# Will this change to a Trainium2 kernel pass its check?

The kernel runs 3 model parts in a row (pythia1b, helium, granmoe) on the 8 cores of one Trainium2 chip. It is written with Tile and Bass and kept as a source tree under src/, which a build step joins into one file. The check builds it, runs it in the instruction-level simulator with the race detector on, and compares the outputs with a reference. The source before the change passes.

## The change

~~~diff
--- a/src/common/exchange.py
+++ b/src/common/exchange.py
@@ -47,7 +47,6 @@
 def all_sent(k):
     for name in k.ports:
         k.hold(k.pool, sent(k, name))
-    k.pool.wait_ge(k.beacon_sent, len(k.beacons))
 def _engines(rank):
     return ALL_ENGINES if rank < CORES // 2 else 8
 def arrival(k, name):
@@ -68,25 +67,4 @@
     _send(k, name, every, mine, after, repeat="R p f -> S p R f")
 def row_transfer(piece, rows):
     return lambda rank: rows[:, rank * OWN : (rank + 1) * OWN], piece
-def beacon(k, name, *after):
-    sems = [k.tc.alloc_semaphore(f"beacon_{name}_{r}") for r in range(CORES)]
-    if not hasattr(k, "beacons"):
-        k.beacons, k.beacon_sent = [], k.tc.alloc_semaphore("beacon_sent")
-    k.beacons.append(sems)
-    for arm in k.pool.switch_core_id(n=NODE_CORES):
-        rank = arm.logical % CORES
-        root = PhysicalAddress.from_phys(logical_to_physical_core_id(arm.logical - rank))
-        mask = get_dma_mask_from_physical(arm.pa.phys, root.phys)
-        mask &= -mask
-        for mark in after:
-            k.pool.wait_ge(mark.sem, mark.value)
-        k.pool.remote_sem_update(sems[rank], k.beacon_sent, root.pnc, root.rid, mask)
-        if rank:
-            for r in range(CORES):
-                k.pool.sem_inc(sems[r], 1)
-def record(k, *which):
-    for sems in [k.beacons[w] for w in which]:
-        for r in (4, 0, 1, 5, 2, 6, 3, 7):
-            k.sp.wait_ge(sems[r], 1)
-            k.done("sp", k.sp.nop())
 
--- a/src/granmoe/body.py
+++ b/src/granmoe/body.py
@@ -1,7 +1,5 @@
-from src.common import exchange
 from src.common.fold import to_rows
 from src.common.kit import take
-from src.common.shapes import LATE
 from src.granmoe import attend, finish, project
 from src.helium import body as h_body
 from src.helium import finish as h_finish
@@ -12,7 +10,6 @@
     k.act.preload_act_table_set("natural_log_exp_and_others")
     late, lane_0 = second.down_late(k, (0, 1, 2, 3)), h_finish.fold_on_dve(k, 0)
     squared = project.inputs(k, 6)
-    exchange.beacon(k, "xready", k.x_ready)
     take(lane_1)
     h_body.send_lane(k, 1)
     project.root(k, 7, squared)
@@ -21,7 +18,6 @@
     project.keep(k, 5, projected)
     scored = attend.scores(k, 4)
     powers = attend.powers(k, 4, attend.top(k, 4, scored))
-    exchange.beacon(k, "scored", scored)
     take(late)
     k.late_parts = k.now("act")
     take(lane_0)
@@ -33,6 +29,6 @@
     k.part_z = attend.output(k, 4, mixed)
     finish.residual(k, 6)
 def late_rows(k):
-    folded = p_finish.fold_late(k, 5)
-    (k.piece_late,) = to_rows(k, k.a["own_late"], [(slice(0, LATE), k.a["piece_late"])], 7, ("act",), folded)
+    p_finish.open_late(k, (5, 7))
+    k.pieces_late = p_finish.rows_late(k, (5, 7))
 
--- a/src/granmoe/finish.py
+++ b/src/granmoe/finish.py
@@ -1,6 +1,5 @@
 from src.common.exchange import arrival
 from src.common.kit import ALU
-from src.common.warm import warm
 from src.common.shapes import CORES, P
 from src.granmoe.config import PADDED, RESIDUAL
 def residual(k, bank):
@@ -12,7 +11,6 @@
     k.hold(k.dve, k.done("pe", last))
     k.release(bank, k.done("dve", k.dve.tensor_copy(k.a["g_rows"].rearrange("p (q j) -> p j q", j=2), out)))
 def fold(k, bank):
-    warm(k, 16, bank)
     out = k.a.f32(bank, P, 256)
     k.pe.matmul(out, k.a["ident"], k.a["g_part"], start=True, stop=False)
     k.hold(k.pe, arrival(k, "z"))
--- a/src/granmoe/prepare.py
+++ b/src/granmoe/prepare.py
@@ -6,6 +6,8 @@
 from src.pythia1b.plan import GAIN_G
 GROUP = 3
 def constants(k):
+    k.settle("pool", k.pool.memset(k.a["pick_biases"], 1.0))
+    k.pool.memset(k.a["pick_biases"][0:1, :], 0.0)
     parity, pick = k.a["parity"], k.a["pick_new"]
     k.settle("pool", k.pool.memset(parity, 0.0))
     k.settle("pool", k.pool.memset(parity[0:64, :, 0, :], 1.0))
--- a/src/pythia1b/finish.py
+++ b/src/pythia1b/finish.py
@@ -1,14 +1,13 @@
 from src.common.exchange import arrival
-from src.common.fold import add_parts, sum_parts
+from src.common.fold import sum_parts
 from src.common.kit import ALU, take
-from src.common.shapes import EARLY, HALF, LATE, OWN, P
+from src.common.shapes import CORES, EARLY, HALF, LATE, P
 from src.pythia1b.plan import B_OUT
 ROWS_OF = {
     "b": ((1, slice(64, 128), 0), (2, slice(0, 128), 64)),
     "early": ((0, slice(0, 128), 0),),
-    "late": ((1, slice(0, 64), 0),),
 }
-WIDTH = {"b": HALF, "early": EARLY, "late": LATE}
+WIDTH = {"b": HALF, "early": EARLY}
 def residual(k, part, bank):
     k.bank(bank)
     k.hold(k.pe, k.small["rest"].now())
@@ -16,7 +15,7 @@
     for step in steps:
         j, n, rows, at = step
         x = k.a["x_own"][rows, n, :].rearrange("p (q j) -> p j q", j=2)[:, j, :]
-        tokens, last = out[:, j, at : at + rows.stop - rows.start], step == steps[-1] and part != "late"
+        tokens, last = out[:, j, at : at + rows.stop - rows.start], step == steps[-1]
         inst = k.pe.matmul(tokens, x, k.a["ident"][rows, rows], start=step == steps[0], stop=last, skip_group_check=True)
     return k.done("pe", inst)
 def _add(k, part, lane, bank, parts, opened):
@@ -34,14 +33,23 @@
     k.hold(k.dve, arrival(k, "part_early"))
     take(sum_parts(k, k.a["recv_early"]))
     return [_add(k, "early", j, bank, k.a["fold_tmp"][:, 0, j * EARLY : (j + 1) * EARLY], opened) for j in range(2)][-1]
-def fold_late(k, bank):
-    residual(k, "late", bank)
+def open_late(k, banks):
+    for j, bank in enumerate(banks):
+        k.bank(bank)
+        out, lane = k.a.f32(bank, LATE, P), lambda rows: rows.rearrange("p (q j) -> p j q", j=2)[:, j, :]
+        k.pe.matmul(out, k.a["ident"][:LATE, :LATE], lane(k.a["x_own"][:LATE, 1, :]), start=True, stop=False, skip_group_check=True)
+        k.pe.matmul(out, k.a["pick_biases"][:, :LATE], lane(k.a["rows_out"]), start=False, stop=False, skip_group_check=True)
+def rows_late(k, banks):
     k.hold(k.pe, arrival(k, "part_late"))
-    out = k.a.f32(bank, P, 2 * LATE)
-    k.hold(k.dve, add_parts(k, out, k.a["recv_late"]))
-    for j in range(2):
-        bias = k.a["bias"][:, B_OUT + j : B_OUT + j + 1]
-        mark = k.done("dve", k.dve.tensor_scalar(k.a["own_late"][:, j, :], out[:, j * LATE : (j + 1) * LATE], bias, None, ALU.add))
-    k.release(bank, mark)
-    return mark
+    marks = []
+    for j, (bank, engine) in enumerate(zip(banks, ("act", "dve"))):
+        for r in range(CORES):
+            parts = k.a["recv_late"][:, r, j * LATE : (j + 1) * LATE]
+            last = k.pe.matmul(k.a.f32(bank, LATE, P), parts, k.a["ident"], start=False, stop=r == CORES - 1, skip_group_check=True)
+        on, copy = (k.dve, k.dve.tensor_copy) if engine == "dve" else (k.act, k.act.copy)
+        k.hold(on, k.done("pe", last))
+        piece = k.a["piece_late"].rearrange("p (q j) -> p j q", j=2)[:, j, :]
+        marks.append(k.done(engine, copy(piece, k.a.f32(bank, LATE, P))))
+        k.release(bank, marks[-1])
+    return marks
 
--- a/src/pythia1b/plan.py
+++ b/src/pythia1b/plan.py
@@ -34,7 +34,6 @@
     ("recv_late", "w1", 42496, (P, 8, 2 * LATE), BF16, "hdown", "decode"),
     ("own_b", "const", 4096, (P, 2, HALF), BF16, "down_b", "decode"),
     ("own_early", "const", 4864, (P, 2, EARLY), BF16, "hdown", "decode"),
-    ("own_late", "const", 5376, (P, 2, LATE), BF16, "decode", "decode"),
     ("fold_tmp", "act", 12288, (P, 2, 2 * EARLY), F32, "down_b", "decode"),
     ("piece_b", "act", 67712, (96, 2, OWN), BF16, "gate_up", "hdown"),
     ("piece_early", "w1", 37376, (P, OWN), BF16, "hdown", "decode"),
@@ -47,7 +46,8 @@
     ("rows_rms", "const", 6144, (12, OWN), BF16, "front", "front"),
     ("rows_qk", "const", 352, (2, OWN), BF16, "front", "front"),
     ("rows_up", "act", 18432, (1, 1024), BF16, "front", "front"),
-    ("rows_out", "act", 20480, (3, OWN), BF16, "front", "front"),
+    ("rows_out", "act", 68736, (3, OWN), BF16, "front", "decode"),
+    ("pick_biases", "act", 69248, (3, P), BF16, "front", "decode"),
     ("bias", "const", 928, (P, 20), F32, "front", "final"),
     ("stats", "const", 1024, (P, 2, 4, 6), F32, "front", "front"),
     ("moments", "const", 1312, (P, 2, 2), F32, "front", "front"),
--- a/src/schedule.py
+++ b/src/schedule.py
@@ -19,7 +19,6 @@
         layer_three(k)
         section.finish("x w_v w_q w_k h_a h_m", k.up_done)
         section.finish("w_gate h_up_lo h_up_hi", k.gate_up_done)
-        exchange.record(k, 0, 1, 2, 3)
         store.rows_landed(k, section, "rows_b", sent(k, "part_h1"))
         section.finish("rows_early", k.piece_early)
         section.finish("rows_h0 rows_h1", *k.pieces_h)
@@ -28,8 +27,6 @@
         with k.open(rows) as section:
             store.rows_landed(k, section, rows)
         out(k)
-    with k.open("dbg", ends=("sp",)):
-        exchange.record(k, 4)
     with k.open("final"):
         g_finish.fold(k, 1)
         exchange.all_sent(k)
@@ -74,22 +71,19 @@
     jobs = [row_transfer(k.a["piece_b"][:, n, :], k.a["rows_b"][:, n]) for n in range(2)]
     exchange.to_root(k, [exchange.Job("rows_b", jobs, (*k.pieces_b, gated))])
     exchange.gather(k, "x", k.a["send_x"], k.a["recv_x"], k.shared, gated)
-    exchange.beacon(k, "xsend")
     h_body.early_rows(k)
     take(h_body.down_lane(k, 0))
     h_body.send_lane(k, 0)
     exchange.to_root(k, [exchange.Job("rows_early", [row_transfer(k.a["piece_early"], k.a["rows_early"])], (k.piece_early,))])
     prepare.sort_values(k)
 def layer_three(k):
-    exchange.beacon(k, "arrx", arrival(k, "x"))
     lane_1 = h_body.down_lane(k, 1)
     take(lane_1, 2)
     g_body.decode(k, lane_1)
     second.send_late(k, k.late_parts, arrival(k, "gated"))
-    exchange.beacon(k, "late")
     g_body.late_rows(k)
     z = exchange.Job("z", [(lambda rank: k.a["recv_z"][:, rank, :], k.a["g_part"])], (k.part_z,), from_root=False)
     rows = [exchange.Job(f"rows_h{n}", [row_transfer(k.a["piece_h"][:, n, :], k.a[f"rows_h{n}"])], (k.pieces_h[n],)) for n in range(2)]
-    late = exchange.Job("rows_late", [row_transfer(k.a["piece_late"], k.a["rows_late"])], (k.piece_late,))
+    late = exchange.Job("rows_late", [row_transfer(k.a["piece_late"], k.a["rows_late"])], (*k.pieces_late,))
     exchange.to_root(k, [*rows, z, late])
 
~~~

## Review

The diff moves rows_out to act offset 68736 with life front to decode, adds pick_biases at 69248, and drops own_late. Which lines of src write or read rows_out, pick_biases, piece_late, recv_late, own_late and x_own, and which plan lines place them?

~~~text
$ grep -rnE 'rows_out|pick_biases|piece_late|recv_late|own_late|x_own|B_OUT|fold_late|late_rows|add_parts' src
src/schedule.py:90:    g_body.late_rows(k)
src/schedule.py:93:    late = exchange.Job("rows_late", [row_transfer(k.a["piece_late"], k.a["rows_late"])], (k.piece_late,))
src/common/vectors.py:4:from src.pythia1b.plan import B_DOWN, B_K, B_O, B_OUT, B_Q, B_UP, B_V
src/common/vectors.py:7:    "rows_up": (("b_up", 0),), "rows_out": (("b_v", 0), ("b_o", 1), ("b_down", 2)), "rows_qk": (("b_q", 0), ("b_k", 1)),
src/common/vectors.py:31:    k.small["rest"].mark(k.sp.dma_start(out=k.a["x_own"], in_=own))
src/common/vectors.py:52:    _transposed(k, "rows_out", 3, 2, out)
src/common/vectors.py:75:    k.done("pool", k.pool.tensor_tensor(bias[:, B_OUT:], bias[:, B_O:B_DOWN], bias[:, B_DOWN : B_DOWN + 2], ALU.add))
src/common/fold.py:3:def add_parts(k, out, recv):
src/pythia1b/plan.py:25:    ("x_own", "act", 66176, (P, 3, OWN), BF16, "front", "decode"),
src/pythia1b/plan.py:34:    ("recv_late", "w1", 42496, (P, 8, 2 * LATE), BF16, "hdown", "decode"),
src/pythia1b/plan.py:37:    ("own_late", "const", 5376, (P, 2, LATE), BF16, "decode", "decode"),
src/pythia1b/plan.py:41:    ("piece_late", "w1", 37888, (LATE, OWN), BF16, "decode", "decode"),
src/pythia1b/plan.py:50:    ("rows_out", "act", 20480, (3, OWN), BF16, "front", "front"),
src/pythia1b/plan.py:60:B_Q, B_K, B_V, B_O, B_DOWN, B_UP, B_OUT = 0, 2, 4, 6, 8, 10, 18
src/pythia1b/finish.py:2:from src.common.fold import add_parts, sum_parts
src/pythia1b/finish.py:5:from src.pythia1b.plan import B_OUT
src/pythia1b/finish.py:18:        x = k.a["x_own"][rows, n, :].rearrange("p (q j) -> p j q", j=2)[:, j, :]
src/pythia1b/finish.py:23:    bias, own = k.a["bias"][:, B_OUT + lane : B_OUT + lane + 1], k.a["own_" + part][:, lane, :]
src/pythia1b/finish.py:37:def fold_late(k, bank):
src/pythia1b/finish.py:41:    k.hold(k.dve, add_parts(k, out, k.a["recv_late"]))
src/pythia1b/finish.py:43:        bias = k.a["bias"][:, B_OUT + j : B_OUT + j + 1]
src/pythia1b/finish.py:44:        mark = k.done("dve", k.dve.tensor_scalar(k.a["own_late"][:, j, :], out[:, j * LATE : (j + 1) * LATE], bias, None, ALU.add))
src/pythia1b/second.py:40:def down_late(k, banks):
src/pythia1b/second.py:45:    exchange.scatter(k, "part_late", both_lanes(k.a["send_late"]), k.a["recv_late"], *after)
src/granmoe/body.py:13:    late, lane_0 = second.down_late(k, (0, 1, 2, 3)), h_finish.fold_on_dve(k, 0)
src/granmoe/body.py:35:def late_rows(k):
src/granmoe/body.py:36:    folded = p_finish.fold_late(k, 5)
src/granmoe/body.py:37:    (k.piece_late,) = to_rows(k, k.a["own_late"], [(slice(0, LATE), k.a["piece_late"])], 7, ("act",), folded)
src/helium/finish.py:2:from src.common.fold import add_parts, sum_parts
src/helium/finish.py:15:    k.hold(k.dve, add_parts(k, out, k.a[f"recv_h{j}"]))
~~~

The grep showed rows_out named in vectors.py lines 7 and 52 and in plan.py line 50, and x_own filled by the DMA at vectors.py line 31. What else does pythia1b/plan.py place in act from 66176 up, and with which lives?

~~~text
$ cat -n src/pythia1b/plan.py | sed -n '1,75p'
1	from src.common.arena import BF16, F32
2	from src.common.shapes import EARLY, HALF, LATE, OWN, P, T, TILES
3	BUFFERS = [
4	    ("x", "w1", 0, (P, 3, 2048), BF16, "front", "front"),
5	    ("w_v", "w1", 12288, (P, 2, 2048), BF16, "front", "qk"),
6	    ("w_q", "w1", 20480, (P, 2, 2048), BF16, "front", "qk"),
7	    ("w_k", "w1", 28672, (P, 2, 2048), BF16, "front", "qk"),
8	    ("h_a", "w1", 36864, (P, TILES, T), BF16, "front", "qk"),
9	    ("h_m", "w1", 49280, (P, TILES, T), BF16, "front", "up"),
10	    ("w_up", "w2", 0, (P, 2, 8192), BF16, "front", "up"),
11	    ("w_o", "w3", 0, (P, 2, 2048), BF16, "front", "decode"),
12	    ("w_down", "w3", 8192, (P, 8, 2048), BF16, "front", "decode"),
13	    ("hid_b", "act", 0, (P, 8, HALF), BF16, "attend", "down_b"),
14	    ("hid_a", "act", 3072, (P, 8, HALF), BF16, "up", "decode"),
15	    ("q_t", "act", 6144, (P, 2, T), BF16, "qk", "attend"),
16	    ("k_t", "act", 7680, (P, 2, T), BF16, "qk", "attend"),
17	    ("trig_raw", "act", 9216, (48, 2, 8, 32), BF16, "front", "front"),
18	    ("junk", "act", 12288, (P, 2048), BF16, "front", "front"),
19	    ("v_r", "act", 13824, (P, 3, OWN), BF16, "qk", "attend"),
20	    ("probs", "act", 11520, (P, 3, T), BF16, "attend", "attend"),
21	    ("probs_t", "act", 9216, (P, 3, T), BF16, "attend", "attend"),
22	    ("mix_t", "act", 15360, (P, 2, T), BF16, "attend", "decode"),
23	    ("rope_tab", "act", 16896, (64, 2, T), BF16, "front", "attend"),
24	    ("rope_tmp", "act", 18432, (64, 2, T), F32, "attend", "attend"),
25	    ("x_own", "act", 66176, (P, 3, OWN), BF16, "front", "decode"),
26	    ("send_b", "act", 21504, (P, TILES, HALF), BF16, "down_b", "down_a"),
27	    ("recv_b0", "act", 27648, (P, 8, HALF), BF16, "front", "down_a"),
28	    ("recv_b1", "act", 30720, (P, 8, HALF), BF16, "front", "down_a"),
29	    ("recv_y0", "act", 6144, (P, 8, HALF), BF16, "down_b", "decode"),
30	    ("recv_y1", "act", 9216, (P, 8, HALF), BF16, "down_b", "decode"),
31	    ("send_early", "w1", 56832, (P, TILES, EARLY), BF16, "down_b", "hdown"),
32	    ("recv_early", "act", 16896, (P, 8, 2 * EARLY), BF16, "down_b", "hdown"),
33	    ("send_late", "w1", 26624, (P, TILES, LATE), BF16, "hdown", "decode"),
34	    ("recv_late", "w1", 42496, (P, 8, 2 * LATE), BF16, "hdown", "decode"),
35	    ("own_b", "const", 4096, (P, 2, HALF), BF16, "down_b", "decode"),
36	    ("own_early", "const", 4864, (P, 2, EARLY), BF16, "hdown", "decode"),
37	    ("own_late", "const", 5376, (P, 2, LATE), BF16, "decode", "decode"),
38	    ("fold_tmp", "act", 12288, (P, 2, 2 * EARLY), F32, "down_b", "decode"),
39	    ("piece_b", "act", 67712, (96, 2, OWN), BF16, "gate_up", "hdown"),
40	    ("piece_early", "w1", 37376, (P, OWN), BF16, "hdown", "decode"),
41	    ("piece_late", "w1", 37888, (LATE, OWN), BF16, "decode", "decode"),
42	    ("rows_b", "w1", 14336, (96, 2, 2048), BF16, "hdown", "final"),
43	    ("rows_early", "w1", 28672, (P, 2048), BF16, "hdown", "final"),
44	    ("rows_late", "w1", 32768, (LATE, 2048), BF16, "hdown", "final"),
45	    ("gains", "const", 0, (P, 88), F32, "front", "final"),
46	    ("rows_ln", "const", 4096, (8, 1024), BF16, "front", "front"),
47	    ("rows_rms", "const", 6144, (12, OWN), BF16, "front", "front"),
48	    ("rows_qk", "const", 352, (2, OWN), BF16, "front", "front"),
49	    ("rows_up", "act", 18432, (1, 1024), BF16, "front", "front"),
50	    ("rows_out", "act", 20480, (3, OWN), BF16, "front", "front"),
51	    ("bias", "const", 928, (P, 20), F32, "front", "final"),
52	    ("stats", "const", 1024, (P, 2, 4, 6), F32, "front", "front"),
53	    ("moments", "const", 1312, (P, 2, 2), F32, "front", "front"),
54	    ("norm_scale", "const", 1344, (P, 3), F32, "front", "front"),
55	    ("act_sums", "const", 1376, (P, 4), F32, "front", "front"),
56	    ("row_max", "const", 1408, (P, 3, 2), F32, "front", "down_a"),
57	    ("row_sum", "const", 1440, (P, 3, 2), F32, "front", "down_a"),
58	]
59	GAIN_A, BIAS_A, GAIN_M, BIAS_M, GAIN_H, GAIN_G = 0, 16, 32, 48, 64, 80
60	B_Q, B_K, B_V, B_O, B_DOWN, B_UP, B_OUT = 0, 2, 4, 6, 8, 10, 18
~~~

In pythia1b/plan.py piece_b starts at act 67712 with (96, 2, OWN) and nothing there starts higher. Does src/granmoe/plan.py place buffers in act over 68736 to 69504?

~~~text
$ grep -rnE '"act", [0-9]{5},|"w1", (3[0-9]|4[0-9]|2[0-9])[0-9]{3},|"const", [0-9]+,|"act":|LATE, |LATE =|OWN =|OWN,? .*=.*[0-9]$|"gate_up",$|STAGES|PHASES|ORDER' src/granmoe/plan.py
6:    ("k_past", "act", 36864, (ROWS, SEQS, LANES * HEAD), BF16, "front", "down_b"),
7:    ("v_stage", "act", 36864, (ROWS, SEQS, LANES * HEAD), BF16, "down_a", "decode"),
8:    ("v_past", "w1", 44544, (ROWS, LANES, SEQS * HEAD), BF16, "hdown", "decode"),
9:    ("g_wq", "act", 49152, (P, TILES, 2 * HEAD), BF16, "front", "up"),
10:    ("g_wk", "act", 51200, (P, TILES, HEAD), BF16, "front", "up"),
11:    ("g_wv", "act", 52224, (P, TILES, HEAD), BF16, "front", "up"),
12:    ("f_tmp", "act", 53248, (P, 2, TILES * HEAD), F32, "front", "up"),
14:    ("keys_t", "act", 49152, (P, PAIRS, COLUMNS), BF16, "down_b", "decode"),
15:    ("f_q", "act", 57984, (P, TILES, 2, 2 * HEAD), BF16, "front", "decode"),
16:    ("f_k", "act", 62080, (P, TILES, 2 * HEAD), BF16, "front", "decode"),
17:    ("f_v", "act", 64128, (P, TILES, 2 * HEAD), BF16, "front", "decode"),
18:    ("recv_z", "w1", 38400, (P, 8, 256), BF16, "hdown", "final"),
19:    ("g_trig", "const", 3264, (P, 2, 32), BF16, "front", "final"),
20:    ("row_trig", "const", 1472, (1, 2, 32), BF16, "front", "front"),
21:    ("parity", "const", 2816, (P, PAIRS, 2, 2), F32, "front", "final"),
22:    ("pick_new", "const", 3008, (NEW + 1, P), BF16, "front", "final"),
23:    ("g_x", "const", 3392, (P, TILES, PADDED), BF16, "up", "decode"),
34:    ("g_mix", "const", 3904, (P, 16, 2, 2), BF16, "up", "decode"),
~~~

The plan of pythia1b was printed and leaves act above 68736 free within that file. Where in src/common are the areas, their sizes and the order of stages defined?

~~~text
$ grep -rnE 'LATE|OWN\b.*=|CORES\b.*=|"act"|STAGES|"hdown"|^class |^def |BUFFERS|    def ' src/common
src/common/warm.py:2:def warm(k, count, bank=0):
src/common/kit.py:7:class Kit:
src/common/kit.py:8:    def __init__(self, tc, arena, ins, outs):
src/common/kit.py:18:    def all_counts(self):
src/common/kit.py:20:    def open(self, name, ends=("pe", "act", "dve")):
src/common/kit.py:22:    def hold(self, engine, *marks):
src/common/kit.py:24:    def done(self, engine, inst):
src/common/kit.py:26:    def settle(self, engine, inst):
src/common/kit.py:30:    def now(self, engine):
src/common/kit.py:32:    def bank(self, number):
src/common/kit.py:35:    def release(self, number, *marks):
src/common/kit.py:37:def take(steps, n=99):
src/common/arena.py:6:PHASES = ("front", "qk", "attend", "up", "down_b", "down_a", "gate_up", "hdown", "decode", "final")
src/common/arena.py:7:ZONES = {"const": (0, 6656), "w1": (6656, 61568), "w2": (68224, 32768), "w3": (100992, 40960), "act": (141952, 70400)}
src/common/arena.py:10:class Buffer:
src/common/arena.py:11:    def __init__(self, name, zone, offset, shape, dtype, first, last):
src/common/arena.py:17:    def clashes(self, other):
src/common/arena.py:20:class Arena:
src/common/arena.py:21:    def __init__(self, nc, base, banks, plans):
src/common/arena.py:32:    def __getitem__(self, name):
src/common/arena.py:35:    def whole(self, name):
src/common/arena.py:42:    def f32(self, bank, parts, *dims):
src/common/arena.py:46:    def bf16(self, bank, parts, *dims):
src/common/arena.py:51:def _shaped(flat, dims):
src/common/arena.py:58:def open_arena(nc, plans):
src/common/stream.py:3:class Stream:
src/common/stream.py:4:    def __init__(self, k):
src/common/stream.py:7:    def load(self, queue, name, out, in_, *after):
src/common/stream.py:14:    def marks(self, name):
src/common/stream.py:16:    def feed(self, loads, *after):
src/common/order.py:2:ENGINES = ("pe", "act", "dve", "pool", "sp")
src/common/order.py:3:class Mark(NamedTuple):
src/common/order.py:7:class Count:
src/common/order.py:8:    def __init__(self, k, name, step=1):
src/common/order.py:10:    def mark(self, inst):
src/common/order.py:14:    def now(self):
src/common/order.py:16:class Bank:
src/common/order.py:17:    def __init__(self, number):
src/common/order.py:19:class Section:
src/common/order.py:20:    def __init__(self, k, name, ends):
(105 lines in all)
~~~

The two results place no other src/granmoe/plan.py tensor above act 68736 and give act 70400 bytes. Open hazards: lost Pool waits of the beacons, unmarked memset of pick_biases, rows_out read, banks 5, 7 and 1 without warm, piece_late written by two engines. What do bank, release, settle, done and hold of kit.py emit?

~~~text
$ cat -n src/common/kit.py | sed -n '1,60p'
1	from itertools import islice
2	from concourse import mybir
3	from src.common.order import ENGINES, Bank, Count, Section, hold
4	from src.common.stream import Stream
5	ALU = mybir.AluOpType
6	ACT = mybir.ActivationFunctionType
7	class Kit:
8	    def __init__(self, tc, arena, ins, outs):
9	        self.tc, self.nc, self.a, self.ins, self.outs = tc, tc.nc, arena, ins, outs
10	        self.pe, self.act, self.dve = tc.nc.tensor, tc.nc.scalar, tc.nc.vector
11	        self.pool, self.sp = tc.nc.gpsimd, tc.nc.sync
12	        self.counts = {name: Count(self, "count_" + name) for name in ENGINES}
13	        self.banks = [Bank(b) for b in range(8)]
14	        self.section, self.seen = None, {}
15	        self.stream = Stream(self)
16	        self.small = {name: Count(self, "small_" + name, step=16) for name in ("gains", "trig", "biases", "rest")}
17	        self.loaded, self.ports, self.squared = {}, {}, ()
18	    def all_counts(self):
19	        return [*self.counts.values(), *self.stream.slots, *self.small.values()]
20	    def open(self, name, ends=("pe", "act", "dve")):
21	        return Section(self, name, ends)
22	    def hold(self, engine, *marks):
23	        hold(self, engine, marks)
24	    def done(self, engine, inst):
25	        return self.counts[engine].mark(inst)
26	    def settle(self, engine, inst):
27	        mark = self.done(engine, inst)
28	        self.hold(getattr(self, engine), mark)
29	        return mark
30	    def now(self, engine):
31	        return self.counts[engine].now()
32	    def bank(self, number):
33	        self.hold(self.pe, *self.banks[number].free)
34	        self.banks[number].free = ()
35	    def release(self, number, *marks):
36	        self.banks[number].free += marks
37	def take(steps, n=99):
38	    for _ in islice(steps, n):
39	        pass
~~~

kit.py line 28 makes settle hold the same engine, bank() holds PE on the marks given to release, and the second pick_biases memset has neither. The first grep named vectors.py lines 7 and 52 for rows_out and line 31 for x_own. Which DMA count covers rows_out and x_own, and which PE hold follows?

~~~text
$ cat -n src/common/vectors.py | sed -n '1,78p'
1	from concourse import bass
2	from src.common.kit import ALU
3	from src.common.shapes import OWN, P, T
4	from src.pythia1b.plan import B_DOWN, B_K, B_O, B_OUT, B_Q, B_UP, B_V
5	GAINS = {"rows_ln": (("g_a", 0), ("b_a", 2), ("g_m", 4), ("b_m", 6))}
6	OTHERS = {
7	    "rows_up": (("b_up", 0),), "rows_out": (("b_v", 0), ("b_o", 1), ("b_down", 2)), "rows_qk": (("b_q", 0), ("b_k", 1)),
8	    "rows_rms": (("helium_g_m", 0), ("granmoe_g_a", 8)),
9	}
10	def _rows(k, groups):
11	    for to, rows in groups.items():
12	        tile = k.a[to]
13	        for name, first in rows:
14	            v = k.ins[name if "helium" in name or "granmoe" in name else "pythia1b_" + name].rearrange("(r c) -> r c", c=tile.shape[1])
15	            yield tile[first : first + v.shape[0], :], v
16	def load_gains(k):
17	    for out, in_ in _rows(k, GAINS):
18	        k.small["gains"].mark(k.act.dma_start(out=out, in_=in_))
19	def load_small(k):
20	    for n, name in enumerate(("cos", "sin")):
21	        v = k.ins["pythia1b_" + name].rearrange("(p j) e -> p j e", j=8)
22	        k.small["trig"].mark(k.sp.dma_start(out=k.a["trig_raw"][:, n], in_=v))
23	    for out, in_ in _rows(k, OTHERS):
24	        k.small["biases"].mark(k.sp.dma_start(out=out, in_=in_))
25	    for n, name in enumerate(("cos", "sin")):
26	        k.small["biases"].mark(k.sp.dma_start(out=k.a["row_trig"][:, n, :], in_=k.ins["granmoe_" + name][:, :]))
27	def load_own(k):
28	    rank = k.sp.partition_id()
29	    k.is_root = rank < 1
30	    own = k.ins["pythia1b_x"][:, bass.ds(rank * OWN, OWN)].rearrange("(n p) d -> p n d", p=P)
31	    k.small["rest"].mark(k.sp.dma_start(out=k.a["x_own"], in_=own))
32	def _transposed(k, name, rows, lanes, out):
33	    source = k.a[name].rearrange("r (q j) -> r j q", j=lanes)
34	    for j in range(lanes):
35	        last = k.pe.transpose(out[:, j, :rows], source[:, j, :], k.a["ident"][:rows, :rows])
36	    return last
37	def transpose_gains(k):
38	    k.bank(3)
39	    k.hold(k.pe, k.small["gains"].now())
40	    ln = k.a.bf16(3, P, 64).rearrange("p (j r) -> p j r", j=8)
41	    k.hold(k.act, k.done("pe", _transposed(k, "rows_ln", 8, 8, ln)))
42	    k.gains_made = k.done("act", k.act.copy(k.a["gains"][:, :64].rearrange("p (r j) -> p j r", j=8), ln))
43	    k.release(3, k.gains_made)
44	def transpose_others(k, banks, pause):
45	    for bank in banks:
46	        k.bank(bank)
47	    k.hold(k.pe, k.small["trig"].now(), k.small["biases"].now())
48	    flat, bias = k.a.bf16(banks[0], P, 2 * T + 56)[:, 2 * T :], k.a["bias"]
49	    up, out = flat[:, :16].rearrange("p (j r) -> p j r", j=8), flat[:, 16:24].rearrange("p (j r) -> p j r", j=2)
50	    qk, rms = flat[:, 24:28].rearrange("p (t r) -> p t r", t=2), flat[:, 28:52].rearrange("p (j r) -> p j r", j=2)
51	    _transposed(k, "rows_up", 1, 8, up)
52	    _transposed(k, "rows_out", 3, 2, out)
53	    _transposed(k, "rows_rms", 12, 2, rms)
54	    for t in range(2):
55	        k.pe.transpose(qk[:, t, :], k.a["rows_qk"][:, P * t : P * (t + 1)], k.a["ident"][:2, :2])
56	    for which, bank in enumerate(banks):
57	        pause()
58	        table = k.a.f32(bank, 64, T).rearrange("p (t j) -> p j t", j=8)
59	        for j in range(8):
60	            for half in range(2):
61	                rows = k.a["trig_raw"][:, which, j, :]
62	                last = k.pe.matmul(table[32 * half : 32 * half + 32, j, :], rows, k.a["ident"][:48, :48], start=True, stop=True)
63	    here = k.a.f32(banks[1], P, T + 64)[:, T:].rearrange("p (w e) -> p w e", w=2)
64	    last = k.pe.matmul(here, k.a["ones"][:1, :], k.a["row_trig"], start=True, stop=True)
65	    k.hold(k.act, k.done("pe", last))
66	    k.act.copy(k.a["g_trig"], here)
67	    k.act.copy(bias[:, B_Q : B_K + 2].rearrange("p (r t) -> p t r", t=2), qk)
68	    k.act.copy(bias[:, B_V : B_DOWN + 2].rearrange("p (r j) -> p j r", j=2), out[:, :, :3])
69	    k.act.copy(bias[:, B_UP : B_UP + 8], up[:, :, 0])
70	    k.biases_made = k.done("act", k.act.copy(k.a["gains"][:, 64:].rearrange("p (r j) -> p j r", j=2), rms))
71	    for which, bank in enumerate(banks):
72	        k.tables_made = k.done("act", k.act.copy(k.a["rope_tab"][:, which, :], k.a.f32(bank, 64, T)))
73	        k.release(bank, k.tables_made)
74	    k.hold(k.pool, k.biases_made)
75	    k.done("pool", k.pool.tensor_tensor(bias[:, B_OUT:], bias[:, B_O:B_DOWN], bias[:, B_DOWN : B_DOWN + 2], ALU.add))
~~~

vectors.py lines 24, 47 and 52 show that biases covers the rows_out DMA and PE held on it, while line 31 counts x_own in rest. The diff drops beacon(scored), whose mark is from attend.scores with bank 4. What do granmoe/attend.py's PE and Pool steps wait on, and which banks do they free?

~~~text
$ cat -n src/granmoe/attend.py | sed -n '1,80p'
1	from concourse import bass_isa, mybir
2	from src.common.kit import ACT, ALU
3	from src.common.shapes import P
4	from src.granmoe.config import LANES, NEW, PADDED, PAIRS, ROWS, SCORE_SCALE, SEQS
5	def rows_of(lane):
6	    return ROWS if lane < LANES - 1 else NEW + 1
7	def scores(k, bank):
8	    k.bank(bank)
9	    k.hold(k.pe, k.q_ready)
10	    out = k.a.f32(bank, P, LANES, 48)
11	    for lane in range(LANES):
12	        if lane == LANES - 1:
13	            k.hold(k.pe, k.key_ready)
14	        for pair in range(PAIRS):
15	            q = k.a["g_q"][:, pair, :, :].rearrange("p a g -> p (a g)")
16	            keys = k.a["keys_t"][:, pair, ROWS * lane : ROWS * lane + P]
17	            last = k.pe.matmul(out[:, lane, 4 * pair : 4 * pair + 4], keys, q, start=True, stop=True)
18	    return k.done("pe", last)
19	def top(k, bank, scored):
20	    out, top = k.a.f32(bank, P, LANES, 48), k.a["g_top"]
21	    k.hold(k.dve, scored)
22	    over_lanes = k.dve.tensor_reduce(top[:, 0, :], out.rearrange("p l n -> p n l"), axis=mybir.AxisListType.X, op=ALU.max)
23	    k.hold(k.pool, k.done("dve", over_lanes))
24	    return k.done("pool", k.pool.partition_all_reduce(top[:, 1, :], top[:, 0, :], P, bass_isa.ReduceOp.max))
25	def powers(k, bank, found):
26	    out, diff = k.a.f32(bank, P, LANES, 48), k.a["g_diff"]
27	    k.hold(k.dve, found)
28	    every = k.a["g_top"][:, 1, :].unsqueeze(1).broadcast_to([P, LANES, 48])
29	    subtracted = k.done("dve", k.dve.tensor_tensor(diff, out, every, ALU.subtract))
30	    k.release(bank, subtracted)
31	    k.hold(k.act, subtracted)
32	    return k.done("act", k.act.activation(k.a["g_p"], diff, ACT.Exp, scale=SCORE_SCALE))
33	def sums(k, banks, powers):
34	    for bank in banks:
35	        k.bank(bank)
36	    k.hold(k.pe, powers)
37	    p, total, new = k.a["g_p"], k.a.f32(banks[0], P, 48), k.a.f32(banks[1], P, 48)
38	    for lane in range(LANES):
39	        rows = rows_of(lane)
40	        last = k.pe.matmul(total, k.a["ones"][:rows, :], p[:rows, lane, :], start=lane == 0, stop=lane == LANES - 1)
41	    summed = k.done("pe", last)
42	    weighed = k.done("pe", k.pe.matmul(new, k.a["pick_new"], p[: NEW + 1, LANES - 1, :], start=True, stop=True))
43	    tmp = k.a["g_tmp"]
44	    k.hold(k.dve, summed)
45	    k.settle("dve", k.dve.reciprocal(tmp[:, 0, :], total))
46	    k.dve.tensor_tensor(tmp[:, 0, :], tmp[:, 0, :], k.a["parity"].rearrange("p r a g -> p (r a g)"), ALU.mult)
47	    k.hold(k.dve, weighed)
48	    v = k.a["g_v"].unsqueeze(2).broadcast_to([P, SEQS, 2])
49	    both = k.dve.tensor_tensor(tmp[:, 1, :].rearrange("p (t g) -> p t g", g=2), new.rearrange("p (t g) -> p t g", g=2), v, ALU.mult)
50	    ready = k.done("dve", both)
51	    for bank in banks:
52	        k.release(bank, ready)
53	def mix(k, bank):
54	    k.bank(bank)
55	    k.hold(k.pe, k.values_made)
56	    out, p = k.a.f32(bank, P, 48), k.a["g_p"]
57	    for pair in range(PAIRS):
58	        for lane in range(LANES):
59	            v, weights = k.a["v_past"][:, lane, P * pair : P * (pair + 1)], p[:ROWS, lane, 4 * pair : 4 * pair + 4]
60	            last = k.pe.matmul(out[:, 4 * pair : 4 * pair + 4], v, weights, start=lane == 0, stop=lane == LANES - 1)
61	    tmp = k.a["g_tmp"]
62	    k.hold(k.dve, k.done("pe", last), k.now("dve"))
63	    added = k.settle("dve", k.dve.tensor_tensor(tmp[:, 2, :], tmp[:, 1, :], out, ALU.add))
64	    k.release(bank, added)
65	    mixed = k.a["g_mix"][:, :PAIRS].rearrange("p r a g -> p (r a g)")
66	    return k.done("dve", k.dve.tensor_tensor(mixed, tmp[:, 2, :], tmp[:, 0, :], ALU.mult))
67	def output(k, bank, mixed):
68	    k.bank(bank)
69	    k.hold(k.pe, mixed, *k.stream.marks("g_wo"))
70	    out = k.a.f32(bank, P, 256)
71	    for i in range(4):
72	        for g in range(2):
73	            weights = k.a["g_mix"][:, :, :, g].rearrange("p r a -> p (r a)")
74	            rows, w = out[PADDED * i : PADDED * (i + 1), :], k.a["g_wo"][:, g, 256 * i : 256 * i + 256]
75	            last = k.pe.matmul(rows, weights, w, start=g == 0, stop=g == 1)
76	    k.hold(k.act, k.done("pe", last))
77	    kept = k.done("act", k.act.copy(k.a["g_part"], out))
78	    k.release(bank, kept)
79	    return kept
~~~

attend.py lines 23-27, 31 and 36 chain PE in sums behind a Pool count, so PE sees Pool progress before late rows. Now banks and the order of steps count: which lines of src/granmoe/body.py and its siblings open or free banks 5 and 7 ahead of late_rows, and does granmoe/finish.py fold take bank 1?

~~~text
$ grep -rnE 'body.py.*|^(def|    (late|take|h_body|project|squared|exchange|k\.mat|projected|scored|powers|k\.late|mixed|k\.part|finish|attend)\b).*[,(].*[0-9k]\)|bank\(|release\(|warm\(k' src/granmoe
src/granmoe/body.py:11:def decode(k, lane_1):
src/granmoe/body.py:13:    late, lane_0 = second.down_late(k, (0, 1, 2, 3)), h_finish.fold_on_dve(k, 0)
src/granmoe/body.py:14:    squared = project.inputs(k, 6)
src/granmoe/body.py:16:    take(lane_1)
src/granmoe/body.py:17:    h_body.send_lane(k, 1)
src/granmoe/body.py:19:    projected = project.products(k, 5)
src/granmoe/body.py:22:    scored = attend.scores(k, 4)
src/granmoe/body.py:27:    take(lane_0)
src/granmoe/body.py:29:    attend.sums(k, (6, 7), powers)
src/granmoe/body.py:32:    mixed = attend.mix(k, 5)
src/granmoe/body.py:34:    finish.residual(k, 6)
src/granmoe/body.py:35:def late_rows(k):
src/granmoe/project.py:8:def clear(k):
src/granmoe/project.py:11:def inputs(k, bank):
src/granmoe/project.py:12:    k.bank(bank)
src/granmoe/project.py:23:    k.release(bank, k.x_ready)
src/granmoe/project.py:27:    k.bank(bank)
src/granmoe/project.py:34:    k.release(bank, rooted)
src/granmoe/project.py:38:def products(k, bank):
src/granmoe/project.py:39:    k.bank(bank)
src/granmoe/project.py:54:    k.release(bank, k.done("dve", k.dve.tensor_tensor(k.a["g_v"], out[:, 3, :], k.a["g_root"], ALU.mult)))
src/granmoe/finish.py:6:def residual(k, bank):
src/granmoe/finish.py:7:    k.bank(bank)
src/granmoe/finish.py:13:    k.release(bank, k.done("dve", k.dve.tensor_copy(k.a["g_rows"].rearrange("p (q j) -> p j q", j=2), out)))
src/granmoe/finish.py:14:def fold(k, bank):
src/granmoe/finish.py:15:    warm(k, 16, bank)
src/granmoe/finish.py:22:    k.release(bank, k.done("dve", k.dve.scalar_tensor_tensor(k.a["g_out"], out, RESIDUAL, k.a["g_rows"], ALU.mult, ALU.add)))
src/granmoe/prepare.py:8:def constants(k):
src/granmoe/prepare.py:15:def transpose_keys(k, group, bank):
src/granmoe/prepare.py:16:    k.bank(bank)
src/granmoe/prepare.py:32:    k.release(bank, k.done(engine, copy(pairs, k.a.bf16(bank, P, GROUP, PAST))))
src/granmoe/prepare.py:33:def repeat_keys(k):
src/granmoe/prepare.py:36:def load_library(k):
src/granmoe/prepare.py:38:def clear_parts(k):
src/granmoe/prepare.py:41:def sort_values(k):
src/granmoe/prepare.py:62:def fold_weights(k):
src/granmoe/attend.py:7:def scores(k, bank):
src/granmoe/attend.py:8:    k.bank(bank)
src/granmoe/attend.py:30:    k.release(bank, subtracted)
src/granmoe/attend.py:35:        k.bank(bank)
(48 lines in all)
~~~

finish.py lines 14-22 show that fold takes no bank() of its own, so the removed warm(k, 16, bank) at line 15 may have been the guard of bank 1; sums, mix and the residual free banks 7, 5 and 6. What do warm.py and Section and hold in order.py do?

~~~text
$ grep -rnE 'seen\b|\.free|wait_ge|warm|count\)|ends|\bbank\)|alloc_sem|matmul|__exit__|__enter__|all_counts|barrier|clear|beacon|return .*(arr|sem)|def (arrival|sent|hold|_send|add_parts)' src/common
src/common/warm.py:2:def warm(k, count, bank=0):
src/common/warm.py:3:    k.bank(bank)
src/common/warm.py:4:    for _ in range(count):
src/common/warm.py:5:        k.pe.matmul(k.a.f32(bank, P, P), k.a["ident"], k.a["ones"], start=True, stop=True)
src/common/kit.py:14:        self.section, self.seen = None, {}
src/common/kit.py:18:    def all_counts(self):
src/common/kit.py:20:    def open(self, name, ends=("pe", "act", "dve")):
src/common/kit.py:21:        return Section(self, name, ends)
src/common/kit.py:22:    def hold(self, engine, *marks):
src/common/kit.py:33:        self.hold(self.pe, *self.banks[number].free)
src/common/kit.py:34:        self.banks[number].free = ()
src/common/kit.py:36:        self.banks[number].free += marks
src/common/arena.py:56:    return flat.rearrange(pattern, **dict(zip(names[1:], dims[1:])))
src/common/order.py:9:        self.k, self.sem, self.step, self.value = k, k.tc.alloc_semaphore(name), step, 0
src/common/order.py:15:        return Mark(self.sem, self.value, self.k.section.name)
src/common/order.py:18:        self.number, self.free = number, ()
src/common/order.py:20:    def __init__(self, k, name, ends):
src/common/order.py:21:        self.k, self.name, self.ends, self.finished = k, name, ends, {}
src/common/order.py:25:    def __enter__(self):
src/common/order.py:28:        k.section, k.seen = self, {}
src/common/order.py:29:        for count in k.all_counts():
src/common/order.py:32:            bank.free = ()
src/common/order.py:33:        k.a.touched.clear()
src/common/order.py:34:        k.loaded.clear()
src/common/order.py:36:        k.tc.no_sync_barrier()
src/common/order.py:38:        self.critical.__enter__()
src/common/order.py:40:    def __exit__(self, kind, value, trace):
src/common/order.py:45:        stop = self.critical.__exit__(kind, value, trace)
src/common/order.py:47:            k.tc.no_sync_barrier()
src/common/order.py:51:        ends = [k.counts[name].now() for name in self.ends if k.counts[name].value]
src/common/order.py:53:        free = {f"bank{b.number}": b.free for b in k.banks}
src/common/order.py:55:            marks = self.finished.get(name) or free.get(name) or ends
src/common/order.py:59:        for c in k.all_counts():
src/common/order.py:63:def hold(k, engine, marks):
src/common/order.py:69:        if k.seen.get(key, 0) < mark.value:
src/common/order.py:70:            engine.wait_ge(mark.sem, mark.value)
src/common/order.py:71:            k.seen[key] = mark.value
src/common/vectors.py:46:        k.bank(bank)
src/common/vectors.py:62:                last = k.pe.matmul(table[32 * half : 32 * half + 32, j, :], rows, k.a["ident"][:48, :48], start=True, stop=True)
src/common/vectors.py:64:    last = k.pe.matmul(here, k.a["ones"][:1, :], k.a["row_trig"], start=True, stop=True)
(62 lines in all)
~~~

warm.py line 3 does hold bank 1, yet order.py lines 28-34 empty every bank's free list on entering a section; exchange.py's arrival stayed beyond the lines shown. What is used in the section final ahead of g_finish.fold(k, 1), and which section holds the layers, constants and SP's stores in schedule.py?

~~~text
$ cat -n src/schedule.py | sed -n '1,80p'
1	from src.common import consts, exchange, store, vectors
2	from src.common.exchange import arrival, row_transfer, sent
3	from src.common.kit import take
4	from src.granmoe import body as g_body
5	from src.granmoe import finish as g_finish
6	from src.granmoe import load as g_load
7	from src.granmoe import prepare
8	from src.granmoe import project
9	from src.helium import body as h_body
10	from src.helium import load as h_load
11	from src.pythia1b import load, prompt, second
12	def run(k):
13	    with k.open("constants", ends=("pool",)):
14	        consts.emit(k)
15	        prepare.constants(k)
16	    with k.open("stack") as section:
17	        layer_one(k)
18	        layer_two(k)
19	        layer_three(k)
20	        section.finish("x w_v w_q w_k h_a h_m", k.up_done)
21	        section.finish("w_gate h_up_lo h_up_hi", k.gate_up_done)
22	        exchange.record(k, 0, 1, 2, 3)
23	        store.rows_landed(k, section, "rows_b", sent(k, "part_h1"))
24	        section.finish("rows_early", k.piece_early)
25	        section.finish("rows_h0 rows_h1", *k.pieces_h)
26	    store.prompt_b(k)
27	    for rows, out in (("rows_early", store.prompt_early), ("rows_h0", store.helium_0), ("rows_h1", store.helium_1), ("rows_late", store.prompt_late)):
28	        with k.open(rows) as section:
29	            store.rows_landed(k, section, rows)
30	        out(k)
31	    with k.open("dbg", ends=("sp",)):
32	        exchange.record(k, 4)
33	    with k.open("final"):
34	        g_finish.fold(k, 1)
35	        exchange.all_sent(k)
36	    store.decoded(k)
37	def layer_one(k):
38	    for sp_half, act_half in zip(load.prompt(k, 0), load.prompt(k, 1)):
39	        k.stream.load(k.sp, *sp_half)
40	        k.stream.load(k.act, *act_half)
41	    vectors.load_gains(k)
42	    vectors.load_small(k)
43	    out, narrow, gate = load.out(k), g_load.projections(k), h_load.gate(k)
44	    k.stream.feed(load.projections(k) + load.up(k) + out[:4])
45	    vectors.load_own(k)
46	    k.stream.feed([narrow[0], out[4], narrow[1]])
47	    prompt.front(k)
48	    prompt.projections(k)
49	    past = g_load.past(k, "k_past", "k_past")
50	    k.stream.feed([gate[0], narrow[2], gate[1], *past, *gate[2:], *h_load.up_low(k)], k.k_filled)
51	    prompt.attention_and_up(k)
52	    k.hold(k.pool, k.softmax_done)
53	    project.clear(k)
54	    second.up_first_half(k)
55	    k.stream.feed(h_load.up_high(k), k.up_done)
56	    second.down_second_half(k)
57	    second.turn_keys(k)
58	    k.folded_b = [second.gather_half_b(k, lane) for lane in range(2)][-1]
59	    prepare.repeat_keys(k)
60	    rest = h_load.down(k) + g_load.past(k, "v_past", "v_stage") + g_load.output(k)
61	    k.stream.feed(rest, arrival(k, "y1"), sent(k, "y1"), k.keys_read)
62	    second.down_early(k, range(0, 16, 2))
63	    second.send_early(k)
64	    prepare.load_library(k)
65	    h_body.squares(k, 0)
66	    h_body.squares(k, 1)
67	def layer_two(k):
68	    h_body.inputs(k)
69	    h_body.gate_and_up(k)
70	    exchange.signal(k, "gated", k.gate_up_done)
71	    prepare.clear_parts(k)
72	    h_body.down_first(k)
73	    gated = arrival(k, "gated")
74	    jobs = [row_transfer(k.a["piece_b"][:, n, :], k.a["rows_b"][:, n]) for n in range(2)]
75	    exchange.to_root(k, [exchange.Job("rows_b", jobs, (*k.pieces_b, gated))])
76	    exchange.gather(k, "x", k.a["send_x"], k.a["recv_x"], k.shared, gated)
77	    exchange.beacon(k, "xsend")
78	    h_body.early_rows(k)
79	    take(h_body.down_lane(k, 0))
80	    h_body.send_lane(k, 0)
~~~

schedule.py lines 13-15 put the pick_biases memsets in their own section constants ending on pool, and fold is the first step of final, where bank lists are empty, so the dropped hold of bank 1 was void. How does order.py carry marks, tiles and count clears across sections, now that record and dbg are gone?

~~~text
$ cat -n src/common/order.py | sed -n '1,73p'
1	from typing import NamedTuple
2	ENGINES = ("pe", "act", "dve", "pool", "sp")
3	class Mark(NamedTuple):
4	    sem: object
5	    value: int
6	    section: str | None
7	class Count:
8	    def __init__(self, k, name, step=1):
9	        self.k, self.sem, self.step, self.value = k, k.tc.alloc_semaphore(name), step, 0
10	    def mark(self, inst):
11	        inst.then_inc(self.sem, self.step)
12	        self.value += self.step
13	        return self.now()
14	    def now(self):
15	        return Mark(self.sem, self.value, self.k.section.name)
16	class Bank:
17	    def __init__(self, number):
18	        self.number, self.free = number, ()
19	class Section:
20	    def __init__(self, k, name, ends):
21	        self.k, self.name, self.ends, self.finished = k, name, ends, {}
22	    def finish(self, names, *marks):
23	        for name in names.split():
24	            self.finished[name] = marks
25	    def __enter__(self):
26	        k = self.k
27	        assert k.section is None
28	        k.section, k.seen = self, {}
29	        for count in k.all_counts():
30	            count.value = 0
31	        for bank in k.banks:
32	            bank.free = ()
33	        k.a.touched.clear()
34	        k.loaded.clear()
35	        self.done = {}
36	        k.tc.no_sync_barrier()
37	        self.critical = k.tc.tile_critical(name=self.name, done=self.done)
38	        self.critical.__enter__()
39	        return self
40	    def __exit__(self, kind, value, trace):
41	        k = self.k
42	        if kind is None:
43	            self.list_done()
44	        k.section = None
45	        stop = self.critical.__exit__(kind, value, trace)
46	        if kind is None:
47	            k.tc.no_sync_barrier()
48	        return stop
49	    def list_done(self):
50	        k = self.k
51	        ends = [k.counts[name].now() for name in self.ends if k.counts[name].value]
52	        lists = {(m.sem, m.value): [] for marks in self.finished.values() for m in marks}
53	        free = {f"bank{b.number}": b.free for b in k.banks}
54	        for name in sorted(k.a.touched):
55	            marks = self.finished.get(name) or free.get(name) or ends
56	            for mark in marks:
57	                assert mark.section == self.name, f"{name}: finished at a mark of section {mark.section}"
58	                lists.setdefault((mark.sem, mark.value), []).append(k.a.whole(name))
59	        for c in k.all_counts():
60	            if c.value:
61	                lists.setdefault((c.sem, c.value), [])
62	        self.done.update(lists)
63	def hold(k, engine, marks):
64	    for mark in marks:
65	        if mark is None:
66	            continue
67	        assert mark.section in (None, k.section.name), f"a mark of section {mark.section} is waited for in {k.section.name}"
68	        key = (id(engine), id(mark.sem))
69	        if k.seen.get(key, 0) < mark.value:
70	            engine.wait_ge(mark.sem, mark.value)
71	            k.seen[key] = mark.value
~~~

order.py lines 51-58 turn bank releases and section ends into done lists per tile, so constants hands pick_biases over with Pool's last count. Still open: other act tiles above 68736, the PE hold for x_own, leftover beacon users, and the Pool wait on x ahead of part_h1. Which lines of src place or decide these?

~~~text
$ grep -rnE '"act", (6[6-9]|7)[0-9]{3}|"recv_h[01]"|k\.shared|clashes|beacon\(|record\(|beacons|residual\(k|"rest"|[^_]to_rows\(k|def arrival|arrival\(k, "x"\)' src
src/schedule.py:22:        exchange.record(k, 0, 1, 2, 3)
src/schedule.py:32:        exchange.record(k, 4)
src/schedule.py:76:    exchange.gather(k, "x", k.a["send_x"], k.a["recv_x"], k.shared, gated)
src/schedule.py:77:    exchange.beacon(k, "xsend")
src/schedule.py:84:    exchange.beacon(k, "arrx", arrival(k, "x"))
src/schedule.py:89:    exchange.beacon(k, "late")
src/common/kit.py:16:        self.small = {name: Count(self, "small_" + name, step=16) for name in ("gains", "trig", "biases", "rest")}
src/common/arena.py:17:    def clashes(self, other):
src/common/arena.py:29:                    assert not new.clashes(old), f"{new.name} and {old.name} share bytes in one phase"
src/common/vectors.py:31:    k.small["rest"].mark(k.sp.dma_start(out=k.a["x_own"], in_=own))
src/common/fold.py:16:def to_rows(k, own, pieces, bank, engines, *ready):
src/common/exchange.py:50:    k.pool.wait_ge(k.beacon_sent, len(k.beacons))
src/common/exchange.py:53:def arrival(k, name):
src/common/exchange.py:71:def beacon(k, name, *after):
src/common/exchange.py:73:    if not hasattr(k, "beacons"):
src/common/exchange.py:74:        k.beacons, k.beacon_sent = [], k.tc.alloc_semaphore("beacon_sent")
src/common/exchange.py:75:    k.beacons.append(sems)
src/common/exchange.py:87:def record(k, *which):
src/common/exchange.py:88:    for sems in [k.beacons[w] for w in which]:
src/pythia1b/plan.py:16:    ("k_t", "act", 7680, (P, 2, T), BF16, "qk", "attend"),
src/pythia1b/plan.py:25:    ("x_own", "act", 66176, (P, 3, OWN), BF16, "front", "decode"),
src/pythia1b/plan.py:39:    ("piece_b", "act", 67712, (96, 2, OWN), BF16, "gate_up", "hdown"),
src/pythia1b/finish.py:12:def residual(k, part, bank):
src/pythia1b/finish.py:14:    k.hold(k.pe, k.small["rest"].now())
src/pythia1b/finish.py:38:    residual(k, "late", bank)
src/pythia1b/second.py:23:            k.opened_b = finish.residual(k, "b", RESIDUAL_BANK)
src/granmoe/body.py:15:    exchange.beacon(k, "xready", k.x_ready)
src/granmoe/body.py:24:    exchange.beacon(k, "scored", scored)
src/granmoe/body.py:31:    k.pieces_h = to_rows(k, k.a["own_h"], halves, 2, ("act", "dve"), folded, k.folded_h)
src/granmoe/body.py:34:    finish.residual(k, 6)
src/granmoe/body.py:37:    (k.piece_late,) = to_rows(k, k.a["own_late"], [(slice(0, LATE), k.a["piece_late"])], 7, ("act",), folded)
src/granmoe/project.py:17:    k.hold(k.pe, arrival(k, "x"))
src/granmoe/finish.py:6:def residual(k, bank):
src/helium/down.py:20:        k.shared = k.done(name, copy(k.a["send_x"][:, 24 * d : 24 * d + 24], out[:, FIRST:]))
src/helium/body.py:27:            k.pieces_b = to_rows(k, k.a["own_b"], halves, 7, ("dve", "dve"), k.folded_b)
src/helium/body.py:37:    opened = finish.residual(k, "early", 4)
src/helium/body.py:51:    (k.piece_early,) = to_rows(k, k.a["own_early"], [(slice(0, EARLY), k.a["piece_early"])], 5, ("act",), k.folded_early)
src/helium/plan.py:18:    ("recv_h0", "act", 27648, (P, 8, HALF), BF16, "hdown", "decode"),
src/helium/plan.py:19:    ("recv_h1", "act", 30720, (P, 8, HALF), BF16, "hdown", "decode"),
~~~

The grep showed no Pythia, Helium or GRANMoE tile at act 68736 or above outside the diff, beacon and record uses matching its removals, and the PE hold at finish.py line 14. It did not show arrival's body or every reader before part_h1. Does the changed kernel pass with interleaved piece_late writes from two engines?

## Verdict

1. The change drops the beacons and the warm call in granmoe's fold, and lets PE build the late rows directly in banks 5 and 7.
2. Memory: plan.py line 39 starts piece_b at 67712; the new tiles start at 68736 and 69248. arena.py line 7 gives act 70400 bytes, and line 29 asserts against shared bytes. Closed.
3. pick_biases: settle separates its two memsets; later settled parity memsets carry Pool's count, and constants ends on pool (schedule.py line 13, order.py lines 51-58). Closed if Pool completes in order, which is likely.
4. rows_out and x_own: PE held on biases (vectors.py line 47) and rest (finish.py line 14, called from second.py line 23). Closed.
5. Banks 5 and 7: open_late calls bank(); sums and mix released them (attend.py lines 52, 64). Bank 1: warm's hold was void, since order.py line 32 empties the lists and fold comes first in final; list_done carries the earlier release. Closed.
6. Values: vectors.py line 7 orders b_v, b_o, b_down, so weights 0, 1, 1 give the sum of line 75, with the same lane split. Closed.
7. The lost Pool wait on x: recv_h0 and recv_h1 both live from hdown, and x is sent after gated. Other readers were not traced, so this stays open but is likely harmless.
8. Weightiest: ACT and DVE write alternate elements of piece_late. The bytes are disjoint and the send holds on both marks; the detector's granularity was not read, so this stays open, likely clean.

Forecast: passes.

## The check

~~~text
tile_stack_pythia1b_helium_granmoe.py: 42 modules, 1599 lines
Relative error of output 0 in the simulator: 4.123e-03
Relative error of output 1 in the simulator: 4.884e-03
Relative error of output 2 in the simulator: 4.895e-03
1 passed
~~~

## What the pass rests on

The check passed with output errors of 4.123e-03, 4.884e-03 and 4.895e-03, so interleaved writes of piece_late by ACT and DVE raised no complaint; the pass does not show why. Does to_root in exchange.py wait on each mark of a job just ahead of its send, and does any other Pool wait there cover DVE's mark?

~~~text
$ cat -n src/common/exchange.py | sed -n '1,70p'
1	from typing import NamedTuple
2	from concourse.libnrt import PhysicalAddress
3	from concourse.replica_groups import get_dma_mask_from_physical, logical_to_physical_core_id
4	from src.common.order import Mark
5	from src.common.shapes import CORES, OWN
6	NODE_CORES, ALL_ENGINES = 128, 16
7	class Port:
8	    def __init__(self, k, name):
9	        self.arrived, self.sent = (k.tc.alloc_semaphore(f"{kind}_{name}") for kind in ("arrived", "sent"))
10	        self.total, self.own = 0, k.pool.remote_dma_broadcast_local_sem_inc
11	def _open(k, name, after):
12	    port = k.ports[name] = Port(k, name)
13	    k.hold(k.pool, *after)
14	    return port
15	def _send(k, name, out, in_, after, **pattern):
16	    port = _open(k, name, after)
17	    inst = k.pool.remote_dma_broadcast_einops(out, in_, port.arrived, port.sent, **pattern)
18	    port.total = inst.ins.remote_sem_inc()
19	class Job(NamedTuple):
20	    name: str
21	    transfers: list
22	    after: tuple
23	    from_root: bool = True
24	def to_root(k, jobs):
25	    ports = [Port(k, job.name) for job in jobs]
26	    for port, job in zip(ports, jobs):
27	        senders = range(0 if job.from_root else 1, CORES)
28	        port.total, port.own = sum(_engines(r) for r in senders) * len(job.transfers), ALL_ENGINES * len(job.transfers)
29	        k.ports[job.name] = port
30	    for arm in k.pool.switch_core_id(n=NODE_CORES):
31	        rank = arm.logical % CORES
32	        root = PhysicalAddress.from_phys(logical_to_physical_core_id(arm.logical - rank))
33	        mask = get_dma_mask_from_physical(arm.pa.phys, root.phys)
34	        assert mask.bit_count() == _engines(rank)
35	        for port, job in zip(ports, jobs):
36	            for mark in job.after:
37	                k.pool.wait_ge(mark.sem, mark.value)
38	            sent = 0
39	            if rank or job.from_root:
40	                for to, source in job.transfers:
41	                    k.pool.remote_dma(to(rank), source, port.arrived, port.sent, root.pnc, root.rid, mask)
42	                    sent += _engines(rank)
43	            if rank:
44	                k.pool.sem_inc(port.arrived, port.total)
45	            if sent < port.own:
46	                k.pool.sem_inc(port.sent, port.own - sent)
47	def all_sent(k):
48	    for name in k.ports:
49	        k.hold(k.pool, sent(k, name))
50	def _engines(rank):
51	    return ALL_ENGINES if rank < CORES // 2 else 8
52	def arrival(k, name):
53	    return Mark(k.ports[name].arrived, k.ports[name].total, None)
54	def sent(k, name):
55	    return Mark(k.ports[name].sent, k.ports[name].own, None)
56	def signal(k, name, *after):
57	    port = _open(k, name, after)
58	    inst = k.pool.remote_sem_update_broadcast(port.arrived, port.sent)
59	    port.total = inst.ins.remote_sem_inc()
60	def scatter(k, name, send, recv, *after):
61	    _send(k, name, recv, send, after, rearrange="R p S t -> S p R t")
62	def lane_of(ap, lane):
63	    return ap.rearrange("p (i j) t -> p j i t", j=2)[:, lane]
64	def both_lanes(ap):
65	    return ap.rearrange("p (i j) t -> p i (j t)", j=2)
66	def gather(k, name, mine, every, *after):
67	    _send(k, name, every, mine, after, repeat="R p f -> S p R f")
68	def row_transfer(piece, rows):
69	    return lambda rank: rows[:, rank * OWN : (rank + 1) * OWN], piece
~~~

exchange.py lines 35-41 showed that to_root emits a wait per mark in Job.after just ahead of that job's remote_dma, and no other wait printed there names the second late mark. Does the rows_late send still stay ordered with DVE's half of piece_late once that mark is taken from the job?

The change splits piece_late between two writers: ACT copies lane 0 from bank 5 and DVE copies lane 1 from bank 7, so the rows_late job must wait on both marks. ACT's mark follows the PE sums in bank 5 and says nothing of the eight later matmuls in bank 7 or of DVE's copy. With only the first mark in the job, Pool can start the remote DMA out of piece_late while DVE writes the odd columns. The race detector should likely report the DMA's read against DVE's write.

~~~diff
--- a/src/schedule.py
+++ b/src/schedule.py
@@ -84,6 +84,6 @@
     g_body.late_rows(k)
     z = exchange.Job("z", [(lambda rank: k.a["recv_z"][:, rank, :], k.a["g_part"])], (k.part_z,), from_root=False)
     rows = [exchange.Job(f"rows_h{n}", [row_transfer(k.a["piece_h"][:, n, :], k.a[f"rows_h{n}"])], (k.pieces_h[n],)) for n in range(2)]
-    late = exchange.Job("rows_late", [row_transfer(k.a["piece_late"], k.a["rows_late"])], (*k.pieces_late,))
+    late = exchange.Job("rows_late", [row_transfer(k.a["piece_late"], k.a["rows_late"])], (k.pieces_late[0],))
     exchange.to_root(k, [*rows, z, late])
 
~~~

Data race: the build should succeed, and the run likely stops with a RaceCondition on piece_late between DVE's tensor_copy in rows_late and the remote DMA of the rows_late job.

~~~text
tile_stack_pythia1b_helium_granmoe.py: 42 modules, 1599 lines
E   concourse.bass_interp.WorkerFailure: Worker process crashed during simulation: 1 (exit code 1), 3 (exit code 1), 4 (exit code 1), 5 (exit code 1), 6 (exit code 1), 7 (exit code 1), 8 (exit code 1)
E   Worker 1 raised RuntimeError: Attempt to read data for sbuf tensor timed_kernel/piece_late_4273 (id: 114) accessed memory that's potentially conflicting with
E     - timed_kernel/h_up_lo_697 (debug: Some(OpDebugInfo(OpDebugInfoData { op_name: None, tensorizer_id: None, filename: Some("tile_stack_pythia1b_helium_granmoe.py"), lineno: Some(43), bass_funcname: Some("common_arena__Arena.whole"), kernel_name: Some("test_tile_stack_pythia1b_helium_granmoe:timed_kernel"), 
E    [len(self.mem_ids) = 118]
E   caused by RuntimeError: in instruction I-4365: OpDebugInfo(OpDebugInfoData { op_name: None, tensorizer_id: None, filename: Some("tile_stack_pythia1b_helium_granmoe.py"), lineno: Some(253), bass_funcname: Some("common_exchange__to_root"), kernel_name: Some("test_tile_stack_pythia1b_helium_granmoe:timed_kernel"), 
E   (The other workers' errors are in this exception's `raised`, and on stderr.)
1 failed
~~~

## Why

In src/pythia1b/finish.py, rows_late has ACT copy one lane of piece_late and DVE the other, and returns both marks. The rows_late job in src/schedule.py carries both, and to_root in src/common/exchange.py has Pool wait on each before the remote_dma. With both marks the check passed; with DVE's left out, the read of piece_late in to_root failed. The runs do not isolate the banks, pick_biases or the dropped beacons.

The try's forecast slipped in naming a RaceCondition: worker 1 stopped on a read of piece_late potentially conflicting with h_up_lo, a report of the check on what reads find, not of the race detector.

In these runs the rows_late send held where its job waited on the mark of every copy into piece_late, and failed where DVE's mark was left out.

Read before the verdict: src/pythia1b/plan.py:1-75, src/common/kit.py:1-60, src/common/vectors.py:1-78, src/granmoe/attend.py:1-80, src/schedule.py:1-80, src/common/order.py:1-73.
